# Will this change to a Trainium2 kernel pass its check?

The kernel runs 3 model parts in a row (nemotron, olmoe, olmo) on the 8 cores of one Trainium2 chip. It is written with Tile and Bass and kept as a source tree under src/, which a build step joins into one file. The check builds it, runs it in the instruction-level simulator with the race detector on, and compares the outputs with a reference. The source before the change passes.

## The change

~~~diff
--- a/src/nemotron/config.py
+++ b/src/nemotron/config.py
@@ -18,6 +18,8 @@
 TQ = 24
 NEXT_T, NEXT_D = 128, 2048
 LATE = (T - NEXT_T) // N_CORES
+GROUP, GAINS = 66, 64
+BELOW = 2 * GROUP
 X2_STEP = 5
 X2_ROWS = (16 + LATE) * X2_STEP
 def input_shard_spec():
--- a/src/nemotron/down.py
+++ b/src/nemotron/down.py
@@ -1,7 +1,7 @@
 from src.common.base import ACT, BF16
 from src.common.norms import times
 from src.common.token_rows import by_columns, scatter_rows
-from src.nemotron.config import FF_T, NEXT_D, NEXT_T, T
+from src.nemotron.config import FF_T, NEXT_D, NEXT_T
 TRANSFERS = 2
 REST_TRANSFERS = 2
 def make_room(L):
@@ -23,13 +23,13 @@
 def products(L, banks, columns, i):
     for ps, column in zip(banks, columns):
         L.nc.tensor.matmul(
-            ps[:], lhsT=L.hid[i][:, 0:NEXT_T], rhs=tile_of(L, i, column), start=i == 0, stop=i == FF_T - 1
+            ps[:], lhsT=L.hid[i][:], rhs=tile_of(L, i, column), start=i == 0, stop=i == FF_T - 1
         )
 def products_below(L, banks, qs, i):
     for ps, q in zip(banks, qs):
         for h in range(2):
             L.nc.tensor.matmul(
-                ps[64 * h : 64 * (h + 1), :], lhsT=L.hid[i][:, NEXT_T:T], rhs=tile_of(L, i, below_columns(h, q)),
+                ps[64 * h : 64 * (h + 1), :], lhsT=L.hid_below[:, i], rhs=tile_of(L, i, below_columns(h, q)),
                 start=i == 0, stop=i == FF_T - 1,
             )
 def send_next(L):
@@ -64,6 +64,7 @@
             products_below(L, banks, (2,), i)
         move_out(L, 1, L.part_below[:, 2], banks[0][:], L.rstd_rows[:, 1:2])
     def send(self):
+        self.add_below()
         L = self.L
         flat = lambda tile: tile[:].rearrange("p q c -> p (q c)")
         scatter_rows(L, L.parts_right[:], L.part_right[:], own=False)
--- a/src/nemotron/loads.py
+++ b/src/nemotron/loads.py
@@ -59,6 +59,6 @@
     beside = [up_proj(L, 0, r, r + 1, SHORT) for r in range(BETWEEN, N_CORES)]
     behind_x2 = [up_proj(L, n, r, r + 2) for n in (1, 2) for r in range(0, N_CORES, 2)]
     loads = sum(beside + behind_x2 + [down_proj(L, g) for g in range(2)], [])
-    L.stream.load("n_second", loads[:-1], behind)
-    L.last_load = loads[-1]
+    L.stream.load("n_second", loads[:-2], behind)
+    L.last_loads = loads[-2:]
 
--- a/src/nemotron/norm2.py
+++ b/src/nemotron/norm2.py
@@ -1,8 +1,8 @@
 from src.common.base import ALU, BF16, F32, N_CORES, bcast_lead, bcast_mid
 from src.common.norms import minus_mean_and_variance, powers
 from src.common.pe import accumulate
-from src.nemotron.config import D, EPS, FF_T, KT, NO, T, TH
-from src.nemotron.norm1 import stat_columns, stat_rep
+from src.nemotron.config import BELOW, D, EPS, FF_T, GAINS, GROUP, KT, NO, T, TH
+from src.nemotron.norm1 import stat_columns
 def gains2(L):
     ps = L.ps("gb2", dtype=BF16)
     for i, rows in enumerate(L.gb2_rows):
@@ -11,11 +11,14 @@
     L.h2 = L.sb.norm2.tile([128, NO, N_CORES, 208], BF16, "h2")
     L.g2 = L.sb.keep.tile([128, NO, N_CORES], F32, "g2")
     L.nc.vector.tensor_copy(L.g2[:], cols[:, 0])
-    L.nc.vector.tensor_copy(L.h2[:, :, :, 192:194].rearrange("p n r i -> p i n r"), cols)
+    L.nc.vector.tensor_copy(L.h2[:, :, :, GAINS : GAINS + 2].rearrange("p n r i -> p i n r"), cols)
+def token_columns(ap):
+    return ap.rearrange("p (g c) -> p g c", c=GROUP)[:, :, 0:64]
 def scale2(L, n):
     for r in range(N_CORES):
         one = L.nc.vector.tensor_scalar(
-            out=L.h2[:, n, r, 0:T], in0=L.x2_all[n](r), scalar1=L.g2[:, n, r : r + 1], scalar2=None, op0=ALU.mult
+            out=token_columns(L.h2[:, n, r, 0 : 3 * GROUP]), in0=L.x2_all[n](r).rearrange("p (g c) -> p g c", g=3),
+            scalar1=L.g2[:, n, r : r + 1], scalar2=None, op0=ALU.mult,
         )
         L.xchg.received(one, L.x2_all[n].tile)
 def norm2_sums(L):
@@ -39,9 +42,14 @@
     minus_mean_and_variance(L.nc, m[:], v[:], s[:, 0], s[:, 1], D, EPS)
     powers(L.nc, v[:], log[:], ((L.rstd_rows[:], -1.0),))
 def norm2_rows(L):
-    rep = stat_rep(L)
-    L.rows2 = L.sb.norm2.tile([128, FF_T, T], BF16, "rows2")
+    rep, width = L.ps("rep"), BELOW + 64
+    for k, (lo, hi, a, t) in enumerate(((0, GROUP, 0, 0), (GROUP, 98, 0, 64), (98, BELOW, 1, 0), (BELOW, width, 1, 32))):
+        L.nc.tensor.matmul(
+            rep[:, lo:hi], lhsT=L.cols[:, a, :], rhs=L.c.ident[:, t : t + hi - lo], start=k == 0, stop=True,
+            skip_group_check=True,
+        )
+    L.rows2 = L.sb.norm2.tile([128, FF_T, width], BF16, "rows2")
     for k in range(0, FF_T, 3):
-        stats, pick = bcast_lead(rep[:, 0:T], 3), bcast_mid(L.pick[:, k : k + 3], T)
+        stats, pick = bcast_lead(rep[:, 0:width], 3), bcast_mid(L.pick[:, k : k + 3], width)
         L.nc.vector.tensor_tensor(out=L.rows2[:, k : k + 3], in0=stats, in1=pick, op=ALU.mult)
 
--- a/src/nemotron/plan.py
+++ b/src/nemotron/plan.py
@@ -13,6 +13,7 @@
     "norm2": Span(SIDE, 16 * KIB, "n.project", "n.up"),
     "tail": Span(SIDE + 24 * KIB, 8 * KIB, "n.project", "n.up"),
     "hid": Span(LOW + 56 * KIB, 3456, "n.hidden", "n.hidden"),
+    "hid_rows": Span(LOW + 54 * KIB, 1280, "n.hidden", "n.hidden"),
     "part": Span(MID + 54 * KIB, 9216, "n.down", "n.finish"),
     "recv": Span(R3, 4096, "n.down", "n.finish"),
     "recv_late": Span(R2 + 6144, 5120, "n.down", "e.overflow"),
@@ -27,6 +28,7 @@
     "kk": 7, "z": (5, 6, 4), "zv": 2, "kr": 2, "vp": 3, "gt": (1, 7, 3, 3),
     "s": (1, 0, 7), "pT": (1, 0, 7), "o": (5, 6, 3), "cb": 4,
     "gb2": 3, "x2": (3, 4, 6), "sums": 5, "x2_rows": (7, 0), "tot": 7,
-    "up": (0, 1, 2, 5, 6), "down": (3, 4, 7, 6, 0, 1, 6, 7, 5), "c_own": 2, "sum": (3, 4, 5, 2), "late_sum": (5, 6, 7),
+    "up": (0, 1, 2), "up_below": (5, 6), "down": (3, 4, 7, 0, 5, 6, 1, 0, 7), "hid_t": 0, "c_own": 2,
+    "sum": (3, 4, 7, 2), "late_sum": (5, 6, 7),
 }
 
--- a/src/nemotron/up.py
+++ b/src/nemotron/up.py
@@ -1,58 +1,105 @@
 from src.common.activations import squared_relu
 from src.common.base import BF16, F32, N_CORES
 from src.common.pe import copy_by, keep_warm
-from src.nemotron.config import FF_T, NO, T
-from src.nemotron.norm2 import norm2_row_scales, norm2_rows, norm2_stats, norm2_sums, scale2
+from src.nemotron.config import BELOW, FF_T, GAINS, GROUP, NEXT_T, NO, T
+from src.nemotron.norm2 import norm2_row_scales, norm2_rows, norm2_stats, norm2_sums, scale2, token_columns
 from src.nemotron.qkv import gain_rows
 LATE_UP = 2
+SLOT = 168
+EARLY_BELOW = 12
+HALF = 5
+ORDER = [(n, r) for n in range(NO) for r in range(N_CORES)]
 def expand(L):
     keep_warm(L, 44, "warm_x2")
     scale2(L, 0)
+    L.below = Below(L)
     up(L, {
-        4: lambda: scale2(L, 1), 11: lambda: norm2_sums(L), 12: lambda: norm2_stats(L), 13: lambda: scale2(L, 2),
-        17: lambda: norm2_rows(L), 18: lambda: norm2_row_scales(L),
+        4: lambda: scale2(L, 1), 8: lambda: scale2(L, 2), 14: lambda: norm2_sums(L), 15: lambda: norm2_stats(L),
+        16: lambda: L.below.add(ORDER[:EARLY_BELOW]), 18: lambda: norm2_rows(L), 19: lambda: norm2_row_scales(L),
     })
 def up(L, between):
     nc = L.nc
-    banks = [L.ps("up") for _ in range(5)]
-    relus = [L.sb.norm2.tile([128, T], F32, f"relu{k}") for k in range(3)]
-    where = [(banks[f % 5], (f // 5) * 256) for f in range(FF_T)]
-    order = [(n, r) for n in range(NO) for r in range(N_CORES)]
-    early, late = order[:-LATE_UP], order[-LATE_UP:]
-    def mm(f, n, r, lo=0, hi=T):
+    banks = [L.ps("up") for _ in range(3)]
+    L.relus = [L.sb.norm2.tile([128, NEXT_T], F32, f"relu{k}") for k in range(3)]
+    where = [(banks[f // 3], f % 3 * SLOT) for f in range(FF_T)]
+    early, late = ORDER[:-LATE_UP], ORDER[-LATE_UP:]
+    def mm(f, n, r, lo=0, hi=2 * GROUP - 2):
         ps, c0 = where[f]
         nc.tensor.matmul(
             ps[:, c0 + lo : c0 + hi], lhsT=L.w["w_up"][n, r][:, f * 128 : (f + 1) * 128], rhs=L.h2[:, n, r, lo:hi],
-            start=(n, r) == order[0] and f < 5, stop=(n, r) == order[-1], skip_group_check=True,
+            start=(n, r) == ORDER[0] and f % 3 == 0, stop=(n, r) == ORDER[-1], skip_group_check=True,
         )
     for j, (n, r) in enumerate(early):
         if j in between:
             between[j]()
         for f in range(FF_T):
-            mm(f, n, r, 0, 194)
+            mm(f, n, r)
     gb = L.gb["up"][:, 0 : 2 * FF_T].rearrange("p (f i) -> p f i", i=2)
-    for b in range(5):
-        for f in range(b, FF_T, 5):
+    for b in range(3):
+        for f in range(3 * b, 3 * b + 3):
             for n, r in late:
-                mm(f, n, r, T, 194)
-        for f in range(b, FF_T, 5):
-            copy_by(nc, b)(out=gb[:, f, :], in_=where[f][0][:, where[f][1] + T : where[f][1] + 194])
+                mm(f, n, r, GAINS, GAINS + 2)
+        for f in range(3 * b, 3 * b + 3):
+            ps, c0 = where[f]
+            copy_by(nc, b)(out=gb[:, f, :], in_=ps[:, c0 + GAINS : c0 + GAINS + 2])
     L.arena.enter("n.hidden")
-    L.hid = [L.sb.hid.tile([128, T], BF16, f"hid{f}") for f in range(FF_T)]
+    L.hid = [L.sb.hid.tile([128, NEXT_T], BF16, f"hid{f}") for f in range(FF_T)]
+    L.hid_below = L.sb.hid.tile([128, FF_T, T - NEXT_T], BF16, "hid_below")
+    L.below.rows = L.sb.hid_rows.tile([128, HALF * 128], BF16, "hid_rows")
     def tokens(f):
         for n, r in late:
             mm(f, n, r)
     def finish(f):
         ps, c0 = where[f]
-        out, relu = ps[:, c0 : c0 + T], relus[f % 3]
-        nc.tensor.matmul(out, lhsT=gr[:], rhs=L.rows2[:, f, :], start=False, stop=True, skip_group_check=True)
-        squared_relu(nc, L.hid[f][:], out, relu[:])
+        out = ps[:, c0 : c0 + 2 * GROUP - 2]
+        nc.tensor.matmul(
+            out, lhsT=L.gr_up[:], rhs=L.rows2[:, f, 0 : 2 * GROUP - 2], start=False, stop=True, skip_group_check=True
+        )
+        hid, relu = (t[:].rearrange("p (g c) -> p g c", g=2) for t in (L.hid[f], L.relus[f % 3]))
+        squared_relu(nc, hid, token_columns(ps[:, c0 : c0 + 2 * GROUP]), relu)
     tokens(0)
-    gr = gain_rows(L, "up")
+    L.gr_up = gain_rows(L, "up")
     for f in range(1, FF_T):
         tokens(f)
         if f >= 2:
             finish(f - 2)
     finish(FF_T - 2)
     finish(FF_T - 1)
+class Below:
+    def __init__(self, L):
+        self.L, self.banks = L, [L.ps("up_below") for _ in range(2)]
+    def place(self, f, n=1):
+        bank, at, row = (self.banks[f // 4], f % 4, 0) if f < HALF else (self.banks[0], f - HALF, 64)
+        return bank[row : row + 64, 128 * at : 128 * (at + n)]
+    def add(self, tiles):
+        L = self.L
+        for n, r in tiles:
+            lhsT = L.h2[:, n, r, BELOW : BELOW + T - NEXT_T]
+            for f, count in ((0, 4), (HALF, 4), (4, 1)):
+                rhs = L.w["w_up"][n, r][:, 128 * f : 128 * (f + count)]
+                L.nc.tensor.matmul(
+                    self.place(f, count), lhsT=lhsT, rhs=rhs, start=(n, r) == ORDER[0], stop=False, skip_group_check=True
+                )
+    def finish(self):
+        L = self.L
+        self.add(ORDER[EARLY_BELOW:])
+        for f in range(FF_T):
+            lhsT = L.rows2[:, f, BELOW : BELOW + T - NEXT_T]
+            L.nc.tensor.matmul(
+                self.place(f), lhsT=lhsT, rhs=L.gr_up[:], start=False, stop=True, skip_group_check=True
+            )
+        for k in range(HALF):
+            bank, at, n = (self.banks[0], k, 128) if k < 4 else (self.banks[1], 0, 64)
+            ps, out = bank[0:n, 128 * at : 128 * (at + 1)], self.rows[0:n, 128 * k : 128 * (k + 1)]
+            squared_relu(L.nc, out, ps, L.relus[k % 3][0:n])
+    def transpose(self):
+        L = self.L
+        ps = L.ps("hid_t", [128, HALF, 128], BF16)
+        for k in range(HALF):
+            n = 128 if k < 4 else 64
+            L.nc.tensor.transpose(
+                ps[:, k, 0:n], self.rows[0:n, 128 * k : 128 * (k + 1)], L.c.ident[0:n, 0:n]
+            )
+        L.nc.scalar.copy(out=L.hid_below[:, 0:HALF], in_=ps[:, :, 0:64])
+        L.nc.vector.tensor_copy(L.hid_below[:, HALF:FF_T], ps[:, 0 : FF_T - HALF, 64:128])
 
--- a/src/olmoe/loads.py
+++ b/src/olmoe/loads.py
@@ -32,7 +32,7 @@
 def load_first(L, last, behind):
     L.w = {}
     loads = qkv_loads(L)
-    L.stream.load("e_first", [last, *loads[:1]], behind)
+    L.stream.load("e_first", [*last, *loads[:1]], behind)
     L.ahead = loads[1:]
 def load_ahead(L, behind):
     L.stream.load("e_ahead", L.ahead + out_loads(L) + half_loads(L, 0, "w_gate"), behind)
--- a/src/olmoe/plan.py
+++ b/src/olmoe/plan.py
@@ -5,13 +5,13 @@
     "w_o": Span(SIDE + 24 * KIB, 8 * KIB, "n.down", "e.rows"),
     "half_0": Span(LOW, 56 * KIB, "n.down", "e.gather"),
     "half_0_last": Span(LOW + 56 * KIB, 8 * KIB, "e.attend", "e.gather"),
-    "gate_1": Span(MID, 32 * KIB, "e.rows", "e.expand"),
-    "up_1": Span(MID + 32 * KIB, 32 * KIB, "e.overflow", "e.expand"),
+    "gate_1": Span(MID + 32 * KIB, 32 * KIB, "e.rows", "e.expand"),
+    "up_1": Span(MID, 32 * KIB, "e.overflow", "e.expand"),
     "w_down_ahead": Span(SIDE, 16 * KIB, "e.gather", "e.down"),
     "w_down": Span(LOW, 48 * KIB, "e.expand", "e.down"),
     "x": Span(R4, 4096, "n.down", "e.share"),
     "x_work": Span(MID, 8 * KIB, "e.attend", "e.attend"),
-    "work": Span(MID + 32 * KIB, 20 * KIB, "e.attend", "e.rows"),
+    "work": Span(MID + 8 * KIB, 20 * KIB, "e.attend", "e.rows"),
     "part": Span(SIDE + 10 * KIB, 4096, "e.rows", "e.rows"),
     "x2_rows": Span(SIDE + 14 * KIB, 4096, "e.share", "e.share"),
     "x2": Span(R3, 4096, "e.attend", "e.gather"),
--- a/src/schedule.py
+++ b/src/schedule.py
@@ -59,22 +59,22 @@
     e.x = e.sb.x.tile([NEXT_T, NEXT_D], BF16, "e_x")
     with n.xchg.block("sum", (*n_down.make_room(n), e.x), n_down.TRANSFERS, own_sends=True):
         n_down.send_next(n)
-        e_loads.load_first(e, n.last_load, n.xchg.sent(n.parts))
+        e_loads.load_first(e, n.last_loads, n.xchg.sent(n.parts))
         n_finish.own_centers(n, e.ownsel)
         n_finish.open_next(n)
-        rest = n_down.Rest(n)
-        rest.add_below_next()
+        n.below.finish()
         enter("n.finish")
         n_finish.sum_next(n, e.x, e.rowsel)
         e_loads.load_ahead(e, n.xchg.sent(e.x))
-    return rest
+    return n_down.Rest(n)
 def olmoe(enter, n, e, o, rest):
     enter("e.attend")
     room = (*e_attend.make_room(e), *make_room(e), *n_down.make_rest_room(n))
     with e.xchg.block("rows", room, TRANSFERS + n_down.REST_TRANSFERS + 1, own_sends=True):
         rest.add_right()
+        n.below.transpose()
+        rest.add_below_next()
         e_prepare.spread_input_gain(e)
-        rest.add_below()
         e_attend.start(e)
         e_attend.attend(e, rest.send)
         n_finish.store_next(n, e.x)
~~~

## Review

Nothing has been printed yet beyond the change itself, which moves SBUF spans, PSUM banks and the place of the below-token work. What do the spans and bank tables of the nemotron plan say about who lies where and until which phase?

~~~text
$ cat -n src/nemotron/plan.py | sed -n '1,60p'
1	from src.common.arena import LOW, MID, R1, R2, R3, SIDE, Span
2	from src.common.base import KIB
3	AREAS = {
4	    "w_up": Span(LOW, 54 * KIB, "n.start", "n.up"),
5	    "w_qkv": Span(SIDE, 30 * KIB, "n.start", "n.attend"),
6	    "w_o": Span(R3, 18 * KIB, "n.start", "n.project"),
7	    "w_down": Span(MID, 54 * KIB, "n.up", "n.down"),
8	    "x": Span(R2, 12 * KIB, "n.start", "n.attend"),
9	    "u": Span(LOW + 54 * KIB, 9984, "n.attend", "n.attend"),
10	    "work": Span(MID, 54 * KIB, "n.start", "n.project"),
11	    "mix_all": Span(MID + 54 * KIB, 9216, "n.attend", "n.project"),
12	    "x2_all": Span(LOW + 54 * KIB, 9216, "n.project", "n.up"),
13	    "norm2": Span(SIDE, 16 * KIB, "n.project", "n.up"),
14	    "tail": Span(SIDE + 24 * KIB, 8 * KIB, "n.project", "n.up"),
15	    "hid": Span(LOW + 56 * KIB, 3456, "n.hidden", "n.hidden"),
16	    "part": Span(MID + 54 * KIB, 9216, "n.down", "n.finish"),
17	    "recv": Span(R3, 4096, "n.down", "n.finish"),
18	    "recv_late": Span(R2 + 6144, 5120, "n.down", "e.overflow"),
19	    "x2_rows": Span(R2, 6144, "n.project", "e.overflow"),
20	    "x_rows": Span(LOW + 60 * KIB, 4096, "n.finish", "n.finish"),
21	    "late_rows": Span(R3 + 4096, 5120, "e.overflow", "e.finish"),
22	    "keep": Span(R1, 4096, "n.start", "e.overflow"),
23	}
24	BANKS = {
25	    "warm": 7, "warm_mix": 2, "warm_x2": 6,
26	    "c_row": 6, "xT": (0, 1, 2, 3, 4, 5, 6), "b_a": 7, "tabs": 3, "rstd": 3, "rep": (0, 4),
27	    "kk": 7, "z": (5, 6, 4), "zv": 2, "kr": 2, "vp": 3, "gt": (1, 7, 3, 3),
28	    "s": (1, 0, 7), "pT": (1, 0, 7), "o": (5, 6, 3), "cb": 4,
29	    "gb2": 3, "x2": (3, 4, 6), "sums": 5, "x2_rows": (7, 0), "tot": 7,
30	    "up": (0, 1, 2, 5, 6), "down": (3, 4, 7, 6, 0, 1, 6, 7, 5), "c_own": 2, "sum": (3, 4, 5, 2), "late_sum": (5, 6, 7),
31	}
~~~

The plan puts w_up (LOW), norm2 (SIDE) and x2_all under spans ending at n.up, hid at n.hidden, while Below.finish and transpose use w_up, h2, rows2, relus and hid_rows later. Hazards: A, memory reused early; B, PSUM banks; C, DMA order on the stream. How does the arena end a span: by waits on readers or not?

~~~text
$ cat -n src/common/arena.py | sed -n '1,80p'
1	from collections import Counter
2	from contextlib import contextmanager
3	from itertools import combinations
4	from types import SimpleNamespace
5	from typing import NamedTuple
6	from src.common.base import BF16, F32, KIB, bytes_of
7	from src.common.stages import STAGES
8	SBUF_BYTES = 212832
9	BANK_BYTES = 2 * KIB
10	LOW = 0
11	MID = 64 * KIB
12	SIDE = 128 * KIB
13	R0 = 160 * KIB
14	R1 = R0 + 2560
15	R2 = R1 + 4096
16	R3 = R2 + 12288
17	R4 = R3 + 9216
18	R5 = R4 + 9216
19	R6 = R5 + 5632
20	class Span(NamedTuple):
21	    at: int
22	    size: int
23	    first: str
24	    last: str
25	    def holds(self, stage):
26	        return STAGES.index(self.first) <= STAGES.index(stage) <= STAGES.index(self.last)
27	    def meets(self, other):
28	        bytes_meet = self.at < other.at + other.size and other.at < self.at + self.size
29	        return bytes_meet and (self.holds(other.first) or other.holds(self.first))
30	class Area:
31	    def __init__(self, arena, name, span):
32	        self.arena, self.name, self.span, self.next = arena, name, span, 0
33	    def tile(self, shape, dtype, name, at=None):
34	        start = self.next if at is None else at
35	        end = start + bytes_of(shape, dtype)
36	        self.next = max(self.next, end)
37	        assert end <= self.span.size, f"{self.name}: {name} ends {end - self.span.size} bytes too late"
38	        assert self.span.holds(self.arena.now), f"{self.name} is not there in {self.arena.now}"
39	        return self.arena.sbuf.tile(shape, dtype, name=name, offset=self.span.at + start)
40	    def slots(self, n, shape, dtype, name):
41	        for turn in range(1 << 30):
42	            yield self.tile(shape, dtype, name, at=turn % n * bytes_of(shape, dtype))
43	class Banks:
44	    def __init__(self, arena, plan):
45	        self.arena, self.plan, self.turns = arena, plan, Counter()
46	        for name in plan:
47	            assert isinstance(plan[name], int) or self._ring(name), f"{name} has no banks"
48	    def _ring(self, name):
49	        while isinstance(self.plan[name], str):
50	            name = self.plan[name]
51	        return name
52	    def __call__(self, name, shape=None, dtype=F32):
53	        ring = self._ring(name)
54	        bank = self.plan[ring]
55	        if not isinstance(bank, int):
56	            bank = bank[self.turns[ring] % len(bank)]
57	            self.turns[ring] += 1
58	        shape = shape or [128, BANK_BYTES // (2 if dtype == BF16 else 4)]
59	        return self.arena.psum.tile(shape, dtype, name=f"ps_{name}", offset=BANK_BYTES * bank)
60	class Arena:
61	    def __init__(self, sbuf, psum, plans):
62	        self.sbuf, self.psum, self.plans, self.now = sbuf, psum, plans, STAGES[0]
63	        spans = {f"{layer}.{name}": span for layer, plan in plans.items() for name, span in plan.items()}
64	        for name, span in spans.items():
65	            assert span.at % 32 == 0 and span.at + span.size <= SBUF_BYTES, f"{name} is outside SBUF"
66	        for (a, one), (b, other) in combinations(spans.items(), 2):
67	            assert not one.meets(other), f"{a} and {b} share bytes in one stage"
68	    def enter(self, stage):
69	        assert STAGES.index(stage) >= STAGES.index(self.now), f"{stage} comes before {self.now}"
70	        self.now = stage
71	    def areas(self, layer):
72	        return SimpleNamespace(**{k: Area(self, f"{layer}.{k}", span) for k, span in self.plans[layer].items()})
73	@contextmanager
74	def open_arena(tc, plans):
75	    with tc.tile_pool(name="sbuf", bufs=1) as sbuf, tc.psum_pool(name="psum", bufs=1) as psum:
76	        yield Arena(sbuf, psum, plans)
~~~

The arena file is being opened for its span rules. The olmoe plan is the other side of the shared bytes: which olmoe areas lie on LOW, SIDE and MID, and from which phase?

~~~text
$ cat -n src/olmoe/plan.py | sed -n '1,60p'
1	from src.common.arena import LOW, MID, R1, R2, R3, R4, R5, R6, SIDE, Span
2	from src.common.base import KIB
3	AREAS = {
4	    "w_qkv": Span(SIDE, 24 * KIB, "n.down", "e.attend"),
5	    "w_o": Span(SIDE + 24 * KIB, 8 * KIB, "n.down", "e.rows"),
6	    "half_0": Span(LOW, 56 * KIB, "n.down", "e.gather"),
7	    "half_0_last": Span(LOW + 56 * KIB, 8 * KIB, "e.attend", "e.gather"),
8	    "gate_1": Span(MID, 32 * KIB, "e.rows", "e.expand"),
9	    "up_1": Span(MID + 32 * KIB, 32 * KIB, "e.overflow", "e.expand"),
10	    "w_down_ahead": Span(SIDE, 16 * KIB, "e.gather", "e.down"),
11	    "w_down": Span(LOW, 48 * KIB, "e.expand", "e.down"),
12	    "x": Span(R4, 4096, "n.down", "e.share"),
13	    "x_work": Span(MID, 8 * KIB, "e.attend", "e.attend"),
14	    "work": Span(MID + 32 * KIB, 20 * KIB, "e.attend", "e.rows"),
15	    "part": Span(SIDE + 10 * KIB, 4096, "e.rows", "e.rows"),
16	    "x2_rows": Span(SIDE + 14 * KIB, 4096, "e.share", "e.share"),
17	    "x2": Span(R3, 4096, "e.attend", "e.gather"),
18	    "parts": Span(R3 + 4096, 4096, "e.attend", "e.share"),
19	    "hid_all": Span(SIDE + 16 * KIB, 4 * KIB, "e.gather", "e.down"),
20	    "y_other": Span(SIDE + 31 * KIB, 1024, "e.gather", "o.start"),
21	    "junk": Span(R4, 4096, "e.gather", "e.gather"),
22	    "late": Span(R2, 11 * KIB, "e.gather", "e.finish"),
23	    "y": Span(R2 + 11 * KIB, 1024, "e.down", "o.start"),
24	    "last": Span(SIDE + 20 * KIB, 2 * KIB, "e.down", "e.down"),
25	    "out": Span(R1, 4096, "e.finish", "o.start"),
26	    "over_weights": Span(SIDE + 8 * KIB, 24 * KIB, "e.overflow", "e.overflow"),
27	    "over": Span(R4, 9216, "e.overflow", "e.overflow"),
28	    "over_small": Span(R6, 3072, "e.overflow", "e.overflow"),
29	    "rows": Span(R4 + 4096, 5120, "n.up", "e.rows"),
30	    "make": Span(R6, 5984, "n.up", "e.share"),
31	    "const": Span(R5, 5632, "n.up", "e.finish"),
32	}
33	ATTENTION = ("ga", "xT", "k", "g", "r", "st", "qkT", "s", "rn", "pT", "m")
34	ROWS = ("part", "gates", "gm", "slot", "put", "count", "x2")
35	EXPERTS = ("scales", "hidT", "last_rows", "by_token", "dn")
36	BANKS = {
37	    "warm": 7,
38	    "q": 5, "v": 6, "turns": (0, 1, 2, 3, 4), **dict.fromkeys(ATTENTION + ROWS, "turns"),
39	    "over": (0, 1, 2, 3, 4), "over_out": 5,
40	    "gather": (1, 2, 3, 4), "gate": 0, "up": 5, "last": (6, 1),
41	    "tail": (2, 3, 4, 0, 1), **dict.fromkeys(EXPERTS, "tail"), "y": (5, 6),
42	}
~~~

The arena places tiles at fixed offsets; it asserts that no two spans share bytes in one stage and that an area holds in the stage of an allocation. Neither assertion covers a use after the span, so overlap in use rests on Tile. Hazards: A1 w_qkv on SIDE over norm2; A2 half_0 (LOW, 56 KiB) over w_up and hid_rows at LOW + 54 KiB; A3 gate_1/up_1/work swap in MID; B banks 0, 5, 6; C stream order. Which bytes do the olmoe loads take and in what order?

~~~text
$ cat -n src/olmoe/loads.py | sed -n '1,75p'
1	from src.common.stream import BESIDE, cut, rows_of
2	from src.olmoe.config import HL, KT, XC, XT
3	AHEAD = 4
4	def qkv_loads(L):
5	    loads = []
6	    for n in ("w_q", "w_k", "w_v"):
7	        some, L.w[n] = cut(L.sb.w_qkv, n, rows_of(L.ins[n], KT), [KT], BESIDE)
8	        loads += some
9	    return loads
10	def out_loads(L):
11	    loads, L.w["w_o"] = cut(L.sb.w_o, "wo", L.ins["w_o"].rearrange("(h p) c -> p h c", h=HL), [HL])
12	    return loads
13	def half_loads(L, c, name):
14	    loads = []
15	    for e in range(XC):
16	        half = L.ins[name][e].rearrange("(c p j) f -> c p j f", c=2, j=8)[c]
17	        if c:
18	            area = L.sb.gate_1 if name == "w_gate" else L.sb.up_1
19	        else:
20	            area = L.sb.half_0 if name == "w_gate" or e < XC - 1 else L.sb.half_0_last
21	        some, L.w[name, e, c] = cut(area, f"{name}{e}_{c}", half, [8], 2 * BESIDE if c else None)
22	        loads += some
23	    return loads
24	def down_loads(L, area, experts):
25	    loads = []
26	    for x in experts:
27	        sizes, piece = [4] if x < XT - 1 else [2, 2], BESIDE if x >= XT // 2 else None
28	        some, rows = cut(area, f"wd{x}", rows_of(L.ins["w_down"][x], 4), sizes, piece)
29	        loads += some
30	        L.w["w_down"].append(rows)
31	    return loads
32	def load_first(L, last, behind):
33	    L.w = {}
34	    loads = qkv_loads(L)
35	    L.stream.load("e_first", [last, *loads[:1]], behind)
36	    L.ahead = loads[1:]
37	def load_ahead(L, behind):
38	    L.stream.load("e_ahead", L.ahead + out_loads(L) + half_loads(L, 0, "w_gate"), behind)
39	def load_rest_of_up(L):
40	    L.stream.load("e_up_1", half_loads(L, 1, "w_up"))
41	def load_down_ahead(L):
42	    L.w["w_down"] = []
43	    L.stream.load("e_down_ahead", down_loads(L, L.sb.w_down_ahead, range(AHEAD)))
44	def load_down(L):
45	    L.stream.load("e_down", down_loads(L, L.sb.w_down, range(AHEAD, XT)))
46	def load_rest(L):
47	    L.stream.load("e_rest", half_loads(L, 0, "w_up"))
~~~

The olmoe loads are being read for A1, A2 and C. The schedule gives the program order of both layers: in which order stand the n.down loads, Below.finish, load_ahead, transpose and later loads?

~~~text
$ cat -n src/schedule.py | sed -n '20,99p'
20	from src.olmo.plan import BANKS as O_BANKS
21	from src.olmo.project import project as o_project
22	from src.olmo.scores import all_scores, early_keys
23	from src.olmo.values import mix
24	from src.olmoe import attend as e_attend
25	from src.olmoe import finish as e_finish
26	from src.olmoe import loads as e_loads
27	from src.olmoe import prepare as e_prepare
28	from src.olmoe.down import down as e_down
29	from src.olmoe.experts import expand as e_expand
30	from src.olmoe.experts import gather as e_gather
31	from src.olmoe.overflow import overflow
32	from src.olmoe.plan import BANKS as E_BANKS
33	from src.olmoe.rows import TRANSFERS, make_room, rows, share
34	WARM_X2, WARM_X = 4, 18
35	def run(p):
36	    n = Layer(p, "nemotron", p.outs[0], N_BANKS, warm_cols=128)
37	    e = Layer(p, "olmoe", p.outs[1], E_BANKS)
38	    o = Layer(p, "olmo", p.outs[2], O_BANKS)
39	    rest = nemotron(p.arena.enter, n, e)
40	    olmoe(p.arena.enter, n, e, o, rest)
41	    olmo(p.arena.enter, n, e, o, p)
42	def nemotron(enter, n, e):
43	    enter("n.start")
44	    n_start(n)
45	    enter("n.attend")
46	    n_attend(n)
47	    enter("n.project")
48	    sent = n_project(n)
49	    enter("n.up")
50	    n_loads.load_second(n, [sent])
51	    n.c.fill_rest()
52	    e_prepare.load_small_inputs(e)
53	    e_prepare.make_constants(e)
54	    n_finish.make_selectors(n)
55	    n_expand(n)
56	    enter("n.down")
57	    e_prepare.finish_constants(e)
58	    n_finish.fill_selectors(n)
59	    e.x = e.sb.x.tile([NEXT_T, NEXT_D], BF16, "e_x")
60	    with n.xchg.block("sum", (*n_down.make_room(n), e.x), n_down.TRANSFERS, own_sends=True):
61	        n_down.send_next(n)
62	        e_loads.load_first(e, n.last_load, n.xchg.sent(n.parts))
63	        n_finish.own_centers(n, e.ownsel)
64	        n_finish.open_next(n)
65	        rest = n_down.Rest(n)
66	        rest.add_below_next()
67	        enter("n.finish")
68	        n_finish.sum_next(n, e.x, e.rowsel)
69	        e_loads.load_ahead(e, n.xchg.sent(e.x))
70	    return rest
71	def olmoe(enter, n, e, o, rest):
72	    enter("e.attend")
73	    room = (*e_attend.make_room(e), *make_room(e), *n_down.make_rest_room(n))
74	    with e.xchg.block("rows", room, TRANSFERS + n_down.REST_TRANSFERS + 1, own_sends=True):
75	        rest.add_right()
76	        e_prepare.spread_input_gain(e)
77	        rest.add_below()
78	        e_attend.start(e)
79	        e_attend.attend(e, rest.send)
80	        n_finish.store_next(n, e.x)
81	        enter("e.rows")
82	        rows(e)
83	        enter("e.share")
84	        share(e)
85	        enter("e.late")
86	        e.xchg.settle("rows")
87	    enter("e.overflow")
88	    overflow(e)
89	    e_loads.load_rest_of_up(e)
90	    n_finish.sum_rest(n, e.rowsel)
91	    keep_warm(e, WARM_X2)
92	    enter("e.gather")
93	    e_loads.load_down_ahead(e)
94	    o.x_halves = o.sb.x_halves.tile([B, 2 * D], BF16, "x_halves")
95	    room = (*e_finish.make_room(e), o.x_halves, *n_finish.make_late_room(n), *o_qkv.make_sums_room(o))
96	    with e.xchg.block("hidden", room, e_finish.TRANSFERS + n_finish.TRANSFERS + 1, own_sends=True):
97	        e_gather(e)
98	        enter("e.expand")
99	        e_expand(e)
~~~

The schedule puts load_first ahead of Below.finish, and load_first runs qkv_loads, which cuts w_q, w_k, w_v in e.w_qkv at SIDE; load_ahead, cutting half_0 w_gate at LOW, comes ahead of transpose. Does cut allocate at once, or does the stream do so when it loads?

~~~text
$ grep -rnE .+ src/common/stream.py
1:from typing import Any, NamedTuple
2:from src.common.base import BF16, KIB
3:from src.common.order import hold, let_go
4:BESIDE = 2 * KIB
5:SHORT = 768
6:class Load(NamedTuple):
7:    tile: Any
8:    source: Any
9:    part: Any = None
10:    piece: int | None = None
11:    def start(self, queue):
12:        kw = {} if self.piece is None else {"max_dma_last_dim": self.piece}
13:        return queue.dma_start(out=self.tile[:] if self.part is None else self.part, in_=self.source, **kw)
14:def cut(area, name, source, sizes, piece=None):
15:    loads, slices, at = [], [], 0
16:    for n in sizes:
17:        tile = area.tile([source.shape[0], n, *source.shape[2:]], BF16, f"{name}_{at}")
18:        loads.append(Load(tile, source[:, at : at + n], piece=piece))
19:        slices += [tile[:, i] for i in range(n)]
20:        at += n
21:    return loads, slices
22:def rows_of(weight, k):
23:    return weight.rearrange("(p k) n -> p k n", k=k)
24:class Stream:
25:    LANES = 8
26:    def __init__(self, tc):
27:        self.tc, self.nc = tc, tc.nc
28:        self.lanes = [tc.alloc_semaphore(f"lane{k}") for k in range(self.LANES)]
29:        self.loads, self.last = 0, {}
30:    def load(self, name, loads, after=()):
31:        done, count = {}, {}
32:        with self.tc.tile_critical(name=f"load_{name}", done=done) as section:
33:            for load in loads:
34:                lane = self.lanes[self.loads % self.LANES]
35:                self.loads += 1
36:                if before := count.get(lane, 0):
37:                    self.nc.sync.wait_ge(lane, before)
38:                count[lane] = before + 16
39:                load.start(self.nc.sync).then_inc(lane, 16)
40:                done[lane, count[lane]] = [load.tile]
(55 lines in all)
~~~

The stream file is being listed for cut. The library decides what happens to an older tile when a newer one is put over its bytes: where in lib/ are offsets, overlaps and releases handled?

~~~text
$ grep -rnE 'overlap|released|release_|stale|offset: .*int.*None' lib/concourse
(library or docs, not printed)
~~~

The stream file's cut calls area.tile at once, so load_first places the tiles of w_qkv from SIDE on, where norm2 lies, ahead of Below.finish (A1). The lib grep pointed to tile_rust.pyi 64 to 128 and tile_pool_deps_rust.pyi 15, no rule yet. What do the docs say on a tile used after another takes its bytes?

~~~text
$ grep -rnE 'offset=|same bytes|overlapp|[Rr]elease|use.after|deadlock|still (live|in use)|cycle' docs
(library or docs, not printed)
~~~

The docs grep is to give the rule for tiles that share bytes. For the new add_below in Rest.send, down.py decides which w_down tiles are read late: which columns and tiles do products_below, send_next and Rest use?

~~~text
$ cat -n src/nemotron/down.py | sed -n '1,80p'
1	from src.common.base import ACT, BF16
2	from src.common.norms import times
3	from src.common.token_rows import by_columns, scatter_rows
4	from src.nemotron.config import FF_T, NEXT_D, NEXT_T, T
5	TRANSFERS = 2
6	REST_TRANSFERS = 2
7	def make_room(L):
8	    L.parts = L.sb.recv.tile([NEXT_T, NEXT_D], BF16, "n_parts")
9	    return (L.parts,)
10	def make_rest_room(L):
11	    L.parts_right = L.sb.recv_late.tile([NEXT_T, 1024], BF16, "parts_right")
12	    L.parts_below = L.sb.recv_late.tile([NEXT_T, 3, 512], BF16, "parts_below")
13	    return L.parts_right, L.parts_below
14	def below_columns(h, q):
15	    return 1024 * h + 512 * q if q < 2 else NEXT_D + 512 * h
16	def tile_of(L, i, column):
17	    w, at = (L.w["w_down", 0], column) if column < NEXT_D else (L.w["w_down", 1], column - NEXT_D)
18	    return w[i][:, at : at + 512]
19	def move_out(L, k, out, ps, scale):
20	    if k % 2:
21	        return L.nc.scalar.activation(out=out, in_=ps, func=ACT.Copy, scale=scale)
22	    return times(L.nc, out, ps, scale)
23	def products(L, banks, columns, i):
24	    for ps, column in zip(banks, columns):
25	        L.nc.tensor.matmul(
26	            ps[:], lhsT=L.hid[i][:, 0:NEXT_T], rhs=tile_of(L, i, column), start=i == 0, stop=i == FF_T - 1
27	        )
28	def products_below(L, banks, qs, i):
29	    for ps, q in zip(banks, qs):
30	        for h in range(2):
31	            L.nc.tensor.matmul(
32	                ps[64 * h : 64 * (h + 1), :], lhsT=L.hid[i][:, NEXT_T:T], rhs=tile_of(L, i, below_columns(h, q)),
33	                start=i == 0, stop=i == FF_T - 1,
34	            )
35	def send_next(L):
36	    tile, columns = L.sb.part.tile, range(0, NEXT_D, 512)
37	    part = tile([NEXT_T, NEXT_D], BF16, "part_next")
38	    L.part_below = tile([NEXT_T, 3, 512], BF16, "part_below")
39	    L.part_right = tile([NEXT_T, 1024], BF16, "part_right")
40	    banks = [L.ps("down") for _ in columns]
41	    for i in range(FF_T):
42	        products(L, banks, columns, i)
43	    for k, ps in enumerate(banks):
44	        move_out(L, k, by_columns(part)[:, k], ps[:], L.rstd_rows[:, 0:1])
45	    scatter_rows(L, L.parts[:], part[:])
46	class Rest:
47	    def __init__(self, L):
48	        self.L = L
49	    def add_below_next(self):
50	        L, banks = self.L, [self.L.ps("down") for _ in range(2)]
51	        for i in range(FF_T):
52	            products_below(L, banks, (0, 1), i)
53	        for q, ps in enumerate(banks):
54	            move_out(L, q, L.part_below[:, q], ps[:], L.rstd_rows[:, 1:2])
55	    def add_right(self):
56	        L, banks = self.L, [self.L.ps("down") for _ in range(2)]
57	        for i in range(FF_T):
58	            products(L, banks, (NEXT_D, NEXT_D + 512), i)
59	        for k, ps in enumerate(banks):
60	            move_out(L, k, by_columns(L.part_right)[:, k], ps[:], L.rstd_rows[:, 0:1])
61	    def add_below(self):
62	        L, banks = self.L, [self.L.ps("down")]
63	        for i in range(FF_T):
64	            products_below(L, banks, (2,), i)
65	        move_out(L, 1, L.part_below[:, 2], banks[0][:], L.rstd_rows[:, 1:2])
66	    def send(self):
67	        L = self.L
68	        flat = lambda tile: tile[:].rearrange("p q c -> p (q c)")
69	        scatter_rows(L, L.parts_right[:], L.part_right[:], own=False)
70	        scatter_rows(L, flat(L.parts_below), flat(L.part_below), own=False)
~~~

down.py closes one: add_below reads w_down group 1, columns past NEXT_D (lines 14 to 17), and add_below_next group 0. In the docs grep, docs/SKILL.md 167 names pool.tile with offset. In the library, what text states when a tile placed by offset waits for, or is refused against, an overlapping older tile?

~~~text
$ grep -rnE 'offset|[Rr]eleas|overlap|[Oo]lder|same bytes|dead|last use|evict' lib/concourse/tile_rust.pyi
(library or docs, not printed)
~~~

tile_rust.pyi gave no rule: line 128 has just the offset argument, 174 release and 729 generate_releases. A1, A2 are still open. What do the docs pages say of pool.tile with offset and of a read of a tile after a later tile was placed on its bytes?

~~~text
$ grep -rnE 'offset=N|`offset`|tile\(.*offset|pool\.tile|older tile|earlier tile|tile_critical' docs
(library or docs, not printed)
~~~

The grep pointed to docs/trainium-docs/programming-models/02-tile.md lines 48 to 61 (offset tiles may overlap, the first write waits) and 118 to 140 (critical sections). What does that page say of an access to an older tile after the newer one's first write, in program order, and of what a section's start waits for?

~~~text
$ cat -n docs/trainium-docs/programming-models/02-tile.md | sed -n '46,125p'
(library or docs, not printed)
~~~

The page answered in part: by line 48 the first write of a tile placed with offset= waits for the last use of every tile that was written before it on the same bytes, line 110 keeps dependencies instead of traced order, and lines 62 and 63 name two deadlock cases. Lines about gate_1's load call, the sends' read tracking, xchg.block and down_proj's load sizes were not read. Does the check accept the changed kernel?

## Verdict

1. The change gives the 64 below tokens products of their own: those of the first 12 tiles are added in up, the rest in Below.finish, and transpose follows later. It adds hid_rows and moves PSUM banks, e.work, gate_1 and up_1. 2. Before the change too, a use could come after its span in src/nemotron/plan.py: hid's ends at n.hidden, and send_next reads hid in n.down. The assertion in arena.py line 38 tests allocation alone. 3. load_first cuts w_q at SIDE (stream.py line 17, olmoe plan line 4) and loads it ahead of Below.finish, which still reads h2 in norm2 at SIDE. By 02-tile.md lines 48 and 110 the first write likely waits for that last use, and no line read makes Below.finish need w_q. Line 63 would refuse this if xchg.block is a tc.block; its body was not read, so this is open. 4. half_0 (LOW, 56 KiB) covers w_up and hid_rows; the same wait likely orders it. 5. Ring down gives 3, 4, 7, 0, then 5, 6 to add_right, 1, 0 to add_below_next and 7 to add_below; hid_t on 0 stands before add_below_next. 6. x_work ends at MID + 8 KiB and e.work at MID + 28 KiB; add_below reads group 1 of w_down, likely placed above group 0. 7. gate_1 now covers part at MID + 54 KiB while rest.send may still read it: open, likely tracked by Tile. 8. last_loads holds two loads; if one belonged to group 0, send_next would read a tile whose load is held behind its own send: open, and the risk that weighs most. Likely both belong to group 1, so the outcome is a pass.

Forecast: passes.

## The check

~~~text
tile_stack_nemotron_olmoe_olmo_b.py: 51 modules, 2890 lines
Relative error of output 0 in the simulator: 6.171e-03
Relative error of output 1 in the simulator: 7.142e-03
Relative error of output 2 in the simulator: 8.822e-03
1 passed
~~~

## What the pass rests on

The check passed with relative errors up to 8.822e-03, which does not show which guard mattered. The heaviest open hazard was whether the two deferred loads both belong to group 1 of w_down. Which loads does down_proj return for each group, and in what order?

~~~text
$ cat -n src/nemotron/loads.py | sed -n '1,66p'
1	from src.common.base import BF16, F32, N_CORES
2	from src.common.stream import SHORT, Load, cut
3	from src.nemotron.config import D, FF_T, HEADS, KT, NEXT_D, ROT, T, TH, TQ, XB, XC
4	BETWEEN = 6
5	def by_partition(w):
6	    return w.rearrange("(b p c) f -> p b c f", b=XB, p=128)
7	def load_inputs(L, make_identities, ones_under):
8	    nc, ins, work = L.nc, L.ins, L.sb.work
9	    L.x = [L.sb.x.tile([TH + 1, 2, D // XB], BF16, f"x{b}") for b in range(XB)]
10	    L.b_row = work.tile([128, D // XB], BF16, "b_row")
11	    nc.vector.memset(L.b_row[:].bitcast(F32), 0.0)
12	    make_identities(L)
13	    ones = [ones_under(L, 0, nc.vector), ones_under(L, 1, nc.gpsimd)]
14	    x = ins["x"].rearrange("(a p) (b f) -> b p a f", p=TH, b=XB)
15	    L.g1 = work.tile([128, KT], BF16, "g1")
16	    g_a = ins["g_a"][:].rearrange("(b p c) -> p b c", b=XB, p=128)
17	    gain = Load(L.g1, g_a, L.g1[:].rearrange("p (b c) -> p b c", b=XB))
18	    first, second = (Load(L.x[b], x[b], L.x[b][0:TH]) for b in range(XB))
19	    L.stream.single(first, ones)
20	    L.stream.single(gain)
21	    L.stream.single(second, ones)
22	    L.trig = work.tile([2 * TQ, T // TQ, ROT], BF16, "trig")
23	    loads = [Load(L.b_row, ins["b_a"][:].rearrange("(b f) -> b f", b=XB), L.b_row[0:XB])]
24	    for i, name in enumerate(("cos", "sin")):
25	        loads.append(Load(L.trig, ins[name].rearrange("(q s) f -> q s f", q=TQ), L.trig[i * TQ : (i + 1) * TQ]))
26	    L.stream.small("n_vectors", loads)
27	def k_q_v(L):
28	    loads = []
29	    for name, n in (("w_k", XC), ("w_q", 4), ("w_v", XC)):
30	        for b in range(XB):
31	            some, slices = cut(L.sb.w_qkv, f"{name}{b}", by_partition(L.ins[name])[:, b], [n] * (XC // n))
32	            loads += some
33	            L.w.setdefault(name, []).extend(slices)
34	    return loads
35	def out_proj(L):
36	    wo = L.ins["w_o"].rearrange("(r h p) f -> h p r f", r=N_CORES, h=HEADS)
37	    loads, L.w["w_o"] = zip(*(cut(L.sb.w_o, f"wo{h}", wo[h], [N_CORES]) for h in range(HEADS)))
38	    return sum(loads, [])
39	def norm2_gains(L):
40	    names = ("g_m", "b_m")
41	    L.gb2_rows = [L.sb.work.tile([KT, 128], BF16, f"{name}_rows") for name in names]
42	    return [Load(t, L.ins[name][:].rearrange("(k p) -> k p", p=128)) for t, name in zip(L.gb2_rows, names)]
43	def up_proj(L, n, lo, hi, piece=None):
44	    wu = L.ins["w_up"].rearrange("(r n p) f -> n p r f", r=N_CORES, n=3)
45	    loads, slices = cut(L.sb.w_up, f"wu{n}_{lo}", wu[n][:, lo:hi], [hi - lo], piece)
46	    L.w["w_up"] |= {(n, r): one for r, one in zip(range(lo, hi), slices)}
47	    return loads
48	def down_proj(L, g):
49	    wd = L.ins["w_down"].rearrange("(i p) f -> p i f", p=128)
50	    columns, tiles = (slice(NEXT_D, D), [3, 3, 3]) if g else (slice(0, NEXT_D), [3, 3, 2, 1])
51	    loads, L.w["w_down", g] = cut(L.sb.w_down, f"wd{g}", wd[:, :, columns], tiles)
52	    return loads
53	def load_first(L):
54	    L.w = {"w_up": {}}
55	    L.stream.load("n_first", k_q_v(L) + norm2_gains(L) + out_proj(L))
56	def load_between(L, behind):
57	    L.stream.load("n_between", sum([up_proj(L, 0, r, r + 1, SHORT) for r in range(BETWEEN)], []), behind)
58	def load_second(L, behind):
59	    beside = [up_proj(L, 0, r, r + 1, SHORT) for r in range(BETWEEN, N_CORES)]
60	    behind_x2 = [up_proj(L, n, r, r + 2) for n in (1, 2) for r in range(0, N_CORES, 2)]
61	    loads = sum(beside + behind_x2 + [down_proj(L, g) for g in range(2)], [])
62	    L.stream.load("n_second", loads[:-2], behind)
63	    L.last_loads = loads[-2:]
~~~

The lines settle it: down_proj gives group 1 three loads (line 50), so the deferred two are of group 1, and send_next, reading columns below NEXT_D, needs neither. Another guard is the bank choice for up_below, held from step 16 to Below.finish. Which callers take rep, gt, sums and tot, in which ring turn?

~~~text
$ grep -rnE '\.ps\("(rep|gt|sums|tot|x2_rows|up_below|up|c_own|sum|gb2|x2)"|stat_rep\(|gain_rows\(|up_below' src
src/nemotron/norm1.py:80:def stat_rep(L):
src/nemotron/norm1.py:81:    rep = L.ps("rep")
src/nemotron/norm2.py:7:    ps = L.ps("gb2", dtype=BF16)
src/nemotron/norm2.py:25:    tot = L.ps("tot")
src/nemotron/norm2.py:45:    rep, width = L.ps("rep"), BELOW + 64
src/nemotron/project.py:23:    L.x2_ps = [L.ps("x2") for _ in range(NO)]
src/nemotron/project.py:37:    sums = L.ps("sums")
src/nemotron/project.py:57:        ps = L.ps("x2_rows")[0:n, 0 : 128 * NO]
src/nemotron/plan.py:31:    "up": (0, 1, 2), "up_below": (5, 6), "down": (3, 4, 7, 0, 5, 6, 1, 0, 7), "hid_t": 0, "c_own": 2,
src/nemotron/up.py:22:    banks = [L.ps("up") for _ in range(3)]
src/nemotron/up.py:61:    L.gr_up = gain_rows(L, "up")
src/nemotron/up.py:70:        self.L, self.banks = L, [L.ps("up_below") for _ in range(2)]
src/nemotron/finish.py:25:    ps = L.ps("c_own", [SPREAD, 3])
src/nemotron/finish.py:38:    L.next_banks = [L.ps("sum", [SPREAD, 512]) for _ in range(4)]
src/nemotron/attend.py:99:        gr["k"] = gain_rows(L, "k")
src/nemotron/attend.py:101:        rep.append(stat_rep(L))
src/nemotron/attend.py:113:    gr["q"] = gain_rows(L, "q")
src/nemotron/attend.py:133:    gr["v"] = gain_rows(L, "v")
src/nemotron/qkv.py:40:def gain_rows(L, name):
src/nemotron/qkv.py:42:    gt = L.ps("gt", dtype=BF16)
src/olmoe/rows.py:24:    banks = [L.ps("x2", [SPREAD, 512]) for _ in range(4)]
src/olmo/finish.py:31:    tiles = [L.ps("sum", [128, 128]) for _ in range(2)]
~~~

The bank callers are being listed over src/. The file src/nemotron/norm2.py holds the norm2 functions that up calls at steps 14, 15, 18 and 19: which PSUM tiles do norm2_sums, norm2_stats, norm2_row_scales and norm2_rows write, and which result does rows2 take from rep?

~~~text
$ cat -n src/nemotron/norm2.py | sed -n '1,60p'
1	from src.common.base import ALU, BF16, F32, N_CORES, bcast_lead, bcast_mid
2	from src.common.norms import minus_mean_and_variance, powers
3	from src.common.pe import accumulate
4	from src.nemotron.config import BELOW, D, EPS, FF_T, GAINS, GROUP, KT, NO, T, TH
5	from src.nemotron.norm1 import stat_columns
6	def gains2(L):
7	    ps = L.ps("gb2", dtype=BF16)
8	    for i, rows in enumerate(L.gb2_rows):
9	        L.nc.tensor.transpose(ps[:, i * KT : (i + 1) * KT], rows[:], L.c.ident[0:KT, 0:KT])
10	    cols = ps[:, 0 : 2 * KT].rearrange("p (i r n) -> p i n r", i=2, r=N_CORES, n=NO)
11	    L.h2 = L.sb.norm2.tile([128, NO, N_CORES, 208], BF16, "h2")
12	    L.g2 = L.sb.keep.tile([128, NO, N_CORES], F32, "g2")
13	    L.nc.vector.tensor_copy(L.g2[:], cols[:, 0])
14	    L.nc.vector.tensor_copy(L.h2[:, :, :, GAINS : GAINS + 2].rearrange("p n r i -> p i n r"), cols)
15	def token_columns(ap):
16	    return ap.rearrange("p (g c) -> p g c", c=GROUP)[:, :, 0:64]
17	def scale2(L, n):
18	    for r in range(N_CORES):
19	        one = L.nc.vector.tensor_scalar(
20	            out=token_columns(L.h2[:, n, r, 0 : 3 * GROUP]), in0=L.x2_all[n](r).rearrange("p (g c) -> p g c", g=3),
21	            scalar1=L.g2[:, n, r : r + 1], scalar2=None, op0=ALU.mult,
22	        )
23	        L.xchg.received(one, L.x2_all[n].tile)
24	def norm2_sums(L):
25	    tot = L.ps("tot")
26	    L.tot = tot[:, 0:8].rearrange("p (b i) -> p b i", i=2)
27	    blocks = [(slice(0, 128), 0, 0), (slice(128, T), 1, 0), (slice(128, T), 1, 64)]
28	    blocks += [(slice(a * TH, (a + 1) * TH), 2 + a, 0) for a in range(2)]
29	    for k, (tokens, b, row) in enumerate(blocks):
30	        pairs = ((L.part[:, i, tokens], L.odd_even[:]) for i in range(2))
31	        out = L.tot[row : row + tokens.stop - tokens.start, b]
32	        accumulate(L.nc, out, pairs, start=k == 0, each=L.xchg.reader(L.part), skip_group_check=True)
33	def norm2_stats(L):
34	    s = L.tot[0:TH, 2:4].rearrange("p a i -> p i a")
35	    m, v, log, std = (L.sb.keep.tile([TH, 2], F32, f"n2_{k}") for k in ("m", "v", "log", "std"))
36	    minus_mean_and_variance(L.nc, m[:], v[:], s[:, 0], s[:, 1], D, EPS)
37	    powers(L.nc, v[:], log[:], ((std[:], 0.5),))
38	    stat_columns(L, m, std)
39	def norm2_row_scales(L):
40	    s = L.tot[:, 0:2].rearrange("p b i -> p i b")
41	    m, v, log, L.rstd_rows = (L.sb.keep.tile([128, 2], F32, f"n2_rows_{k}") for k in ("m", "v", "log", "rstd"))
42	    minus_mean_and_variance(L.nc, m[:], v[:], s[:, 0], s[:, 1], D, EPS)
43	    powers(L.nc, v[:], log[:], ((L.rstd_rows[:], -1.0),))
44	def norm2_rows(L):
45	    rep, width = L.ps("rep"), BELOW + 64
46	    for k, (lo, hi, a, t) in enumerate(((0, GROUP, 0, 0), (GROUP, 98, 0, 64), (98, BELOW, 1, 0), (BELOW, width, 1, 32))):
47	        L.nc.tensor.matmul(
48	            rep[:, lo:hi], lhsT=L.cols[:, a, :], rhs=L.c.ident[:, t : t + hi - lo], start=k == 0, stop=True,
49	            skip_group_check=True,
50	        )
51	    L.rows2 = L.sb.norm2.tile([128, FF_T, width], BF16, "rows2")
52	    for k in range(0, FF_T, 3):
53	        stats, pick = bcast_lead(rep[:, 0:width], 3), bcast_mid(L.pick[:, k : k + 3], width)
54	        L.nc.vector.tensor_tensor(out=L.rows2[:, k : k + 3], in0=stats, in1=pick, op=ALU.mult)
~~~

rep is taken at norm1.py line 81 and norm2.py line 45; tot is bank 7 and closed after norm2_row_scales. up_below is taken at up.py line 70 alone. The ring (0, 4) gives norm2_rows its bank by turn. How often does attend.py call stat_rep near line 101, and so which bank does norm2_rows get?

~~~text
$ cat -n src/nemotron/attend.py | sed -n '82,140p'
82	        L, nc, pts = self.L, self.L.nc, self.pts
83	        o = L.ps("o")
84	        nc.tensor.matmul(
85	            o[:, 0:T], lhsT=L.v[:, 0, :], rhs=pts[:, 0:2, :].rearrange("p i t -> p (i t)"),
86	            start=True, stop=False, skip_group_check=True,
87	        )
88	        nc.tensor.matmul(o[:, TH:T], lhsT=L.v[:, 1, :], rhs=pts[:, 2, :], start=False, stop=True, skip_group_check=True)
89	        nc.vector.tensor_copy(out, o[:, 0:T])
90	def heads(L, first, last):
91	    nc, work = L.nc, L.sb.work
92	    h0, h1, h2 = L.heads
93	    gr, rep = {}, []
94	    mix = [work.tile([128, n, T], BF16, f"mix{k}") for k, n in enumerate((1, 2))]
95	    L.rows = work.tile([128, 3, T], BF16, "rows")
96	    L.rstd_bc = work.tile([128, T], F32, "rstd_bc")
97	    fix = lambda h: correct(L, L.z[h][:, 0:T], gr["q"], h)
98	    def tables():
99	        gr["k"] = gain_rows(L, "k")
100	        norm1_tables(L)
101	        rep.append(stat_rep(L))
102	        norm1_rows(L, rep[0], (0,))
103	    gain_columns(L, [L.kk], "k")
104	    parts = project_q(L, {18: tables})
105	    next(parts)
106	    correct(L, L.kk[:, 0:T], gr["k"], 0)
107	    rotate_keys(L)
108	    next(parts)
109	    gain_columns(L, L.z, "q")
110	    h0.masked()
111	    next(parts)
112	    rotate_keys_2(L)
113	    gr["q"] = gain_rows(L, "q")
114	    norm1_rows(L, rep[0], (1, 2))
115	    next(parts)
116	    fix(0)
117	    h0.rotate()
118	    next(parts)
119	    fix(1)
120	    fix(2)
121	    h1.rotate()
122	    project_v(L, 0, 2)
123	    h0.scores()
124	    project_v(L, 2, KT - LATE_V)
125	    h0.exp()
126	    h2.rotate()
127	    h1.masked()
128	    project_v(L, KT - LATE_V, KT, part="gains")
129	    gain_columns(L, [L.zv], "v")
130	    nc.scalar.copy(out=L.rstd_bc[:], in_=L.rstd_ps[:, 0:T])
131	    h0.normalize()
132	    h1.scores()
133	    gr["v"] = gain_rows(L, "v")
134	    h0.transpose()
135	    h1.exp()
136	    project_v(L, KT - LATE_V, KT, part="tokens")
137	    h2.masked()
138	    correct(L, L.zv[:, 0:T], gr["v"], 0)
139	    values(L)
140	    h2.scores()
~~~

attend.py takes rep once in line 101 (bank 0), so the ring (0, 4) in src/nemotron/plan.py gives norm2_rows bank 4. Below writes its banks from step 16 of up, ahead of norm2_rows at step 18, and frees them after Below.finish, which reads rows2. Does the kernel still build when the second up_below bank is 4 instead of 6?

One guard is the bank choice for up_below, 5 and 6, which keeps Below's sums off the bank of rep. With 4 as second bank, Below.add writes bank 4 at step 16 for f = 4. rep in norm2_rows, traced at step 18, then has to wait for the last use of that bank, the squared_relu in Below.finish. That use needs rows2, which norm2_rows computes from rep. The two wait on each other, so Tile's scheduler should refuse the kernel at the build with a deadlock on tile slots.

~~~diff
--- a/src/nemotron/plan.py
+++ b/src/nemotron/plan.py
@@ -28,7 +28,7 @@
     "kk": 7, "z": (5, 6, 4), "zv": 2, "kr": 2, "vp": 3, "gt": (1, 7, 3, 3),
     "s": (1, 0, 7), "pT": (1, 0, 7), "o": (5, 6, 3), "cb": 4,
     "gb2": 3, "x2": (3, 4, 6), "sums": 5, "x2_rows": (7, 0), "tot": 7,
-    "up": (0, 1, 2), "up_below": (5, 6), "down": (3, 4, 7, 0, 5, 6, 1, 0, 7), "hid_t": 0, "c_own": 2,
+    "up": (0, 1, 2), "up_below": (5, 4), "down": (3, 4, 7, 0, 5, 6, 1, 0, 7), "hid_t": 0, "c_own": 2,
     "sum": (3, 4, 7, 2), "late_sum": (5, 6, 7),
 }
 
~~~

The build stops in Tile's scheduler with a deadlock on tile slots: the rep tile on bank 4 waits for the up_below tile, whose last users wait for rows2 and so for rep. The simulator does not start.

~~~text
tile_stack_nemotron_olmoe_olmo_b.py: 51 modules, 2890 lines
E   concourse.bass_interp.DeadlockException: Deadlock detected!
E   Tile w_q_0_1729 (needed by I-5854, InstRemoteWaitInc from src/common/stream.py:32) is waiting for a slot of tag 'offset=131072 bytes=8192 bufs=1 align_bytes=32' of pool 'sbuf' (bufs=1); live tiles on the bytes of that tag's free slots: h2_942.
E   Tile ps_rep_1526 (needed by I-1527, InstMatmult from src/nemotron/norm2.py:47) is waiting for a slot of tag 'offset=8192 bytes=2048 bufs=1 align_bytes=32' of pool 'psum' (bufs=1); all of that tag's slots are held by ps_up_below_1282.
E   If the tiles on a line above must be live at the same time, raise bufs= for their tag or give some of them another tag.
E   If tiles on the same bytes must be live at the same time, give one of them other bytes, for example with offset= or a larger ring window.
Core 0 deadlocked waiting for tile slot w_q_0_1729 (space=SB, bytes=1048576, tag=Some("offset=131072 bytes=8192 bufs=1 align_bytes=32_sbuf_95")) in I-5854
Core 0 deadlocked waiting for tile slot ps_rep_1526 (space=PSUM, bytes=262144, tag=Some("offset=8192 bytes=2048 bufs=1 align_bytes=32_psum_98")) in I-1527
(cores stuck: [0]; every core's waits and its program are in check.log)
1 failed
~~~

## Why

In src/nemotron/plan.py, up_below has PSUM banks 5 and 6, while norm2_rows gets bank 4 for rep, the second turn of its ring. Below.add writes its sums from step 16 of up, traced ahead of rep at step 18; their last use, in Below.finish, needs rows2, which norm2_rows computes from rep. With bank 4 in place of 6, the build deadlocked in Tile's scheduler: ps_rep waited for a slot held by ps_up_below. The runs isolate neither w_q over h2 nor gate_1 over part in the passing version.

In these runs, sums traced before rep, with a last use that needed rows2, held on banks other than rep's bank 4, before and after the change, and the build deadlocked with one such sum on bank 4.

Read before the verdict: src/nemotron/plan.py:1-60, src/common/arena.py:1-80, src/olmoe/plan.py:1-60, src/olmoe/loads.py:1-75, src/schedule.py:20-99, src/nemotron/down.py:1-80, docs/trainium-docs/programming-models/02-tile.md:46-125.
